# Will this change to a Trainium2 kernel pass its check?

The kernel runs 3 model parts in a row (ast, sdxl, stablelm) on the 8 cores of one Trainium2 chip. It is written with Tile and Bass and kept as a source tree under src/, which a build step joins into one file. The check builds it, runs it in the instruction-level simulator with the race detector on, and compares the outputs with a reference. The source before the change passes.

## The change

~~~diff
--- a/src/common/exchange.py
+++ b/src/common/exchange.py
@@ -47,12 +47,12 @@
                 if rank_of(arm) in idle:
                     self.nc.gpsimd.sem_inc(self.sent(name).sem, max(counts))
         self.sent(name).expect(counts.pop())
-    def spread(self, name, src, slot):
+    def spread(self, name, src, slot, eng):
         self.send(name, lambda me, to: [(src, slot(me))], distances=(2, 4, 6, 1), ends=lambda d: f"{name}{d}")
-        for arm in self.nc.vector.switch_core_id(n=ARMS):
-            self.nc.vector.tensor_copy(slot(rank_of(arm)), src).then_inc(self.k.dve.sem, 1)
-        self.k.dve.expect(1)
-        marks = [(self.k.dve, self.k.dve.at), self.got(f"{name}1", 1)]
+        copy, tally = (eng.tensor_copy, self.k.dve) if eng is self.nc.vector else (eng.copy, self.k.act)
+        for arm in eng.switch_core_id(n=ARMS):
+            copy(slot(rank_of(arm)), src).then_inc(tally.sem, 1)
+        marks = [(tally, tally.expect(1)), self.got(f"{name}1", 1)]
         for d in (2, 4, 6):
             tally, mark = self.got(f"{name}{d}", 1)
             marks.append((tally, mark))
--- a/src/sdxl/layer.py
+++ b/src/sdxl/layer.py
@@ -11,7 +11,7 @@
     qkv(k, p, y0, pieces)
     p.ones = zero_row(k, p.Q)
     gather()
-    attend(k, p, HEADS, window=53, gelu_next=False)
+    attend(k, p, HEADS, window=66, gelu_next=False)
     p.load_wide(k, ("b_co", "b_down"))
     memory.clear_q2(k, p)
     return out(k, p, y0)
--- a/src/stablelm/attention.py
+++ b/src/stablelm/attention.py
@@ -1,5 +1,6 @@
 from src.common.dims import ACTF, ALU, AXIS, BF16, HEAD, P, SCALE
 from src.stablelm.config import BLOCKS, HEADS, POSITIONS
+from src.stablelm.output import share_mix
 def scores(k, p, h):
     nc = k.nc
     for c, (first, n) in enumerate(BLOCKS):
@@ -95,6 +96,8 @@
             values(k, p, h - 1, e[h - 1])
         if h == 2:
             turn(k, p, 0)
+            share_mix(k, p, 0)
     values(k, p, HEADS - 1, e[HEADS - 1])
     turn(k, p, 1)
+    share_mix(k, p, 1)
 
--- a/src/stablelm/inputs.py
+++ b/src/stablelm/inputs.py
@@ -15,7 +15,7 @@
         tally.wait(nc.gpsimd, mark)
         tally.wait(nc.vector, mark)
     src = p.hT[:].rearrange("p c n -> p (c n)")
-    p.got["lm_h"] = ex.spread("lm_h", src, lambda r: p.hT_all[:, r].rearrange("p c n -> p (c n)"))
+    p.got["lm_h"] = ex.spread("lm_h", src, lambda r: p.hT_all[:, r].rearrange("p c n -> p (c n)"), nc.vector)
     k.stream.window(40, *p.got["lm_h"])
 def residual(k, p):
     nc, ex = k.nc, k.exchange
--- a/src/stablelm/layer.py
+++ b/src/stablelm/layer.py
@@ -2,7 +2,7 @@
 from src.stablelm.attention import attention
 from src.stablelm.heads import qkv
 from src.stablelm.inputs import residual, share
-from src.stablelm.output import project, share_mix
+from src.stablelm.output import project
 from src.stablelm.plan import nc_pool
 from src.stablelm.weights import add_biases, biases, scale
 def clear(k, p):
@@ -29,6 +29,5 @@
     qkv(k, p)
     k.act.wait(k.nc.tensor, k.act.at)
     attention(k, p)
-    share_mix(k, p)
     project(k, p)
 
--- a/src/stablelm/output.py
+++ b/src/stablelm/output.py
@@ -1,24 +1,27 @@
 from src.common.dims import ALU, CORES
 from src.stablelm.config import BLOCKS, OWN_COLS
-def share_mix(k, p):
-    nc, ex = k.nc, k.exchange
-    for eng in (nc.gpsimd, nc.vector):
+def share_mix(k, p, b):
+    nc = k.nc
+    for eng in (nc.gpsimd, nc.scalar):
         k.act.wait(eng, k.act.at)
-    k.warm(6, k.arena.banks[5])
-    src = p.mixT[:].rearrange("p b n -> p (b n)")
-    p.got["lm_mix"] = ex.spread("lm_mix", src, lambda r: p.mix_all[:, r].rearrange("p b n -> p (b n)"))
+    p.got["lm_mix", b] = k.exchange.spread(f"lm_mix{b}_", p.mixT[:, b, :], lambda r: p.mix_all[:, r, b, :], nc.scalar)
 def project(k, p):
     nc, ex = k.nc, k.exchange
-    k.exchange.reached(nc.tensor, p.got["lm_mix"], lambda: k.warm(12, k.arena.banks[5]))
+    k.warm(6, k.arena.banks[5])
+    for tally, mark in p.got["lm_mix", 0]:
+        tally.wait(nc.tensor, mark)
     tally, mark = p.got["lm_x"]
     tally.wait(nc.vector, mark)
     w = k.stream.use("lm_o")
     for t, (first, n) in enumerate(BLOCKS):
         bank = k.arena.banks[t]
         bank.claim(nc.tensor)
-        for c in range(2 * CORES):
-            lhsT = p.mix_all[:, c // 2, c % 2, first : first + n]
-            ins = nc.tensor.matmul(bank.ap[:n, :OWN_COLS], lhsT=lhsT, rhs=w[:, c, :], start=c == 0, stop=c == 2 * CORES - 1)
+        for b in range(2):
+            if (t, b) == (0, 1):
+                ex.reached(nc.tensor, p.got["lm_mix", 1], lambda: k.warm(6, k.arena.banks[5]))
+            for r in range(CORES):
+                lhsT, first_last = p.mix_all[:, r, b, first : first + n], ((b, r) == (0, 0), (b, r) == (1, CORES - 1))
+                ins = nc.tensor.matmul(bank.ap[:n, :OWN_COLS], lhsT=lhsT, rhs=w[:, 2 * r + b, :], start=first_last[0], stop=first_last[1])
         k.pe.wait(nc.vector, k.pe.tick(ins))
         m = k.dve.tick(nc.vector.tensor_tensor(p.y[:n, t, :], bank.ap[:n, :OWN_COLS], p.xres[:n, t, :], op=ALU.add))
         bank.give(k.dve)
~~~

## Review

The change splits the lm_mix spread into two halves, moves its local copy to the scalar engine, and widens an attend window from 53 to 66. The question here is how src/common/exchange.py sends, counts and waits for each name.

~~~text
$ cat -n src/common/exchange.py | sed -n '1,80p'
1	from concourse import bass
2	from src.common.chip import ARMS, ENGINES, FAR, NEAR, place_of, rank_of
3	from src.common.dims import CORES
4	from src.common.tally import Tally
5	PORTS = 32
6	class Exchange:
7	    def __init__(self, k):
8	        self.k, self.nc = k, k.nc
9	        self.arrivals, self.departures = {}, {}
10	    def arrived(self, name):
11	        if name not in self.arrivals:
12	            self.arrivals[name] = Tally(self.k.tc, f"arrived_{name}")
13	        return self.arrivals[name]
14	    def sent(self, name):
15	        if name not in self.departures:
16	            self.departures[name] = Tally(self.k.tc, f"sent_{name}")
17	        return self.departures[name]
18	    def send(self, name, plan, distances=range(CORES), ends=None):
19	        ends = ends or (lambda d: name)
20	        for d in distances:
21	            self.arrived(ends(d))
22	        counts, idle = set(), []
23	        for arm in self.nc.gpsimd.switch_core_id(n=ARMS):
24	            me = rank_of(arm)
25	            transfers = []
26	            for mask, group in ((NEAR, range(0, 4)), (FAR, range(4, 8))):
27	                pieces = []
28	                for d in distances:
29	                    if d not in group:
30	                        continue
31	                    moves = plan(me, me ^ d)
32	                    end = dict(write_sem=self.arrived(ends(d)).sem, **place_of(arm, me ^ d))
33	                    moves = [m for src, dst in moves for m in cut(src, dst)]
34	                    if mask == FAR:
35	                        moves = moves[len(moves) // 2 :] + moves[: len(moves) // 2]
36	                    pieces += [([src], [bass.Dst(dst, **end)]) for src, dst in moves]
37	                if pieces:
38	                    transfers.append(bass.RemoteDMATransfer(dma_engine_mask=mask, pieces=pieces))
39	            if transfers:
40	                self.nc.gpsimd.remote_dma_fused(transfers, local_sem=self.sent(name).sem)
41	                counts.add(ENGINES * len(transfers))
42	            else:
43	                idle.append(rank_of(arm))
44	        assert len(counts) == 1, (name, counts)
45	        if idle:
46	            for arm in self.nc.gpsimd.switch_core_id(n=ARMS):
47	                if rank_of(arm) in idle:
48	                    self.nc.gpsimd.sem_inc(self.sent(name).sem, max(counts))
49	        self.sent(name).expect(counts.pop())
50	    def spread(self, name, src, slot):
51	        self.send(name, lambda me, to: [(src, slot(me))], distances=(2, 4, 6, 1), ends=lambda d: f"{name}{d}")
52	        for arm in self.nc.vector.switch_core_id(n=ARMS):
53	            self.nc.vector.tensor_copy(slot(rank_of(arm)), src).then_inc(self.k.dve.sem, 1)
54	        self.k.dve.expect(1)
55	        marks = [(self.k.dve, self.k.dve.at), self.got(f"{name}1", 1)]
56	        for d in (2, 4, 6):
57	            tally, mark = self.got(f"{name}{d}", 1)
58	            marks.append((tally, mark))
59	            tally.wait(self.nc.gpsimd, mark)
60	            self.send(f"{name}_on", lambda me, to, d=d: [(slot(me ^ d), slot(me ^ d))], distances=(1,))
61	        return marks + [self.got(f"{name}_on", 3)]
62	    def reached(self, eng, marks, halfway):
63	        tally, mark = marks[2]
64	        tally.wait(eng, mark)
65	        halfway()
66	        for tally, mark in marks:
67	            tally.wait(eng, mark)
68	    def got(self, name, senders):
69	        return self.arrived(name), self.arrived(name).expect(ENGINES * senders)
70	    def drain(self, *names):
71	        for name, tally in self.departures.items():
72	            if not names or name in names:
73	                tally.wait(self.nc.gpsimd, tally.at)
74	def cut(src, dst):
75	    side = dst if "SB" in str(dst.space) else src
76	    first, n = side.start_partition(), side.shape[0]
77	    edges = [0] + [e for e in range(1, n) if (first + e) % PORTS == 0] + [n]
78	    return [(src[a:z], dst[a:z]) for a, z in zip(edges, edges[1:])]
~~~

Lines 50 to 61 show that spread sends to four distances, copies locally on the vector engine, waits on gpsimd and forwards under an _on name; drain filters by name. The question here is what expect returns and how a Tally waits.

~~~text
$ cat -n src/common/tally.py | sed -n '1,70p'
1	class Tally:
2	    def __init__(self, tc, name):
3	        self.sem = tc.alloc_semaphore(name)
4	        self.at = 0
5	        self.seen = {}
6	    def tick(self, ins, by=1):
7	        ins.then_inc(self.sem, by)
8	        self.at += by
9	        return self.at
10	    def expect(self, by):
11	        self.at += by
12	        return self.at
13	    def wait(self, eng, mark):
14	        if mark > self.seen.get(eng.engine, 0):
15	            eng.wait_ge(self.sem, mark)
16	            self.seen[eng.engine] = mark
17	class Slot:
18	    def __init__(self, ap):
19	        self.ap = ap
20	        self.credits = []
21	    def claim(self, eng):
22	        for tally, mark in self.credits:
23	            tally.wait(eng, mark)
24	        self.credits = []
25	    def give(self, tally, mark=None):
26	        self.credits.append((tally, tally.at if mark is None else mark))
~~~

src/common/tally.py lines 10 to 16 show expect returns the new total and wait skips marks already seen on an engine. The question here is what stands in turn in src/stablelm/attention.py, after which the two halves are now sent.

~~~text
$ cat -n src/stablelm/attention.py | sed -n '1,80p'
1	from src.common.dims import ACTF, ALU, AXIS, BF16, HEAD, P, SCALE
2	from src.stablelm.config import BLOCKS, HEADS, POSITIONS
3	def scores(k, p, h):
4	    nc = k.nc
5	    for c, (first, n) in enumerate(BLOCKS):
6	        bank = k.arena.banks[(3 * h + c) % 2]
7	        bank.claim(nc.tensor)
8	        last = first + n
9	        nc.tensor.matmul(bank.ap[:n, :last], lhsT=p.Q[:, h, first:last], rhs=p.K[:, h, :last], start=True, stop=False)
10	        ins = nc.tensor.matmul(bank.ap[:n, first:last], lhsT=k.ident[:n, :n], rhs=p.masks[:n, 0, :n], start=False, stop=True)
11	        k.pe.wait(nc.vector, k.pe.tick(ins))
12	        k.dve.tick(nc.vector.tensor_reduce(p.nmb[:n, h, c : c + 1], bank.ap[:n, :last], axis=AXIS.X, op=ALU.max, negate=True))
13	        bank.give(k.dve)
14	    return k.dve.at
15	def row(k, p, h, mark):
16	    nc = k.nc
17	    bank = k.arena.banks[7]
18	    k.dve.wait(nc.tensor, mark)
19	    bank.claim(nc.tensor)
20	    out = bank.ap[HEAD : HEAD + 1]
21	    for c, (first, n) in enumerate(BLOCKS):
22	        ins = nc.tensor.matmul(out[:, first : first + n], lhsT=p.nmb[:n, h, c : c + 1], rhs=k.ident[:n, :n], start=True, stop=True)
23	    k.pe.wait(nc.scalar, k.pe.tick(ins))
24	    m = k.act.tick(nc.scalar.copy(p.Q[HEAD : HEAD + 1, h, :POSITIONS], out[:, :POSITIONS]))
25	    bank.give(k.act)
26	    return m
27	def probs(k, p, h, mark):
28	    nc = k.nc
29	    k.act.wait(nc.tensor, mark)
30	    pt = p.PT[h % 2]
31	    for c, (first, n) in enumerate(BLOCKS):
32	        bank = k.arena.banks[2 + (3 * h + c) % 3]
33	        bank.claim(nc.tensor)
34	        last = first + n
35	        nc.tensor.matmul(bank.ap[:n, first:POSITIONS], lhsT=p.K[:, h, first:last], rhs=p.Q[:, h, first:POSITIONS], start=True, stop=False)
36	        ins = nc.tensor.matmul(bank.ap[:n, first:last], lhsT=k.ident[:n, :n], rhs=p.masks[:n, 1, :n], start=False, stop=True)
37	        k.pe.wait(nc.scalar, k.pe.tick(ins))
38	        if c == 0:
39	            pt.claim(nc.scalar)
40	        k.act.tick(nc.scalar.activation(pt.ap[:n, c, first:], bank.ap[:n, first:POSITIONS], ACTF.Exp, scale=SCALE))
41	        bank.give(k.act)
42	    return k.act.at
43	def values(k, p, h, mark):
44	    nc, width = k.nc, HEAD + 1
45	    k.act.wait(nc.tensor, mark)
46	    bank, pt = k.arena.banks[5 + h % 2], p.PT[h % 2]
47	    bank.claim(nc.tensor)
48	    for t, (first, n) in enumerate(BLOCKS):
49	        for c in range(t + 1):
50	            keys = BLOCKS[c][1]
51	            ins = nc.tensor.matmul(
52	                bank.ap[:n, t * width : (t + 1) * width], lhsT=pt.ap[:keys, c, first : first + n], rhs=p.V[:keys, c, h, :width], start=c == 0, stop=c == t
53	            )
54	    k.pe.wait(nc.vector, k.pe.tick(ins))
55	    pt.give(k.pe)
56	    src = bank.ap[:, : 3 * width].rearrange("t (b e) -> t b e", b=3)
57	    for rows, blocks in ((P, slice(0, 2)), (BLOCKS[2][1], slice(2, 3))):
58	        n = blocks.stop - blocks.start
59	        rec = p.recs[:rows, h % 2, blocks]
60	        k.dve.wait(nc.vector, k.dve.tick(nc.vector.reciprocal(rec, src[:rows, blocks, HEAD])))
61	        wide = rec.unsqueeze(2).to_broadcast([rows, n, HEAD])
62	        k.dve.tick(nc.vector.tensor_tensor(p.mix[:rows, blocks, h, :], src[:rows, blocks, :HEAD], wide, op=ALU.mult))
63	    bank.give(k.dve)
64	def turn(k, p, b):
65	    nc = k.nc
66	    k.dve.wait(nc.tensor, k.dve.at)
67	    bank = k.arena.banks[7]
68	    bank.claim(nc.tensor)
69	    out = bank.ap.bitcast(BF16)
70	    for c, (first, n) in enumerate(BLOCKS):
71	        src = p.mix[:n, c, 2 * b : 2 * b + 2, :].rearrange("t h e -> t (h e)")
72	        ins = nc.tensor.transpose(out[:, first : first + n], src, k.ident[:n, :n])
73	    k.pe.wait(nc.scalar, k.pe.tick(ins))
74	    k.act.tick(nc.scalar.copy(p.mixT[:, b, :], out[:, :POSITIONS]))
75	    bank.give(k.act)
76	def attention(k, p):
77	    nc = k.nc
78	    k.dve.wait(nc.tensor, p.sums[2])
79	    k.pool.wait(nc.tensor, k.pool.at)
80	    s, r, e = {}, {}, {}
~~~

src/stablelm/attention.py lines 64 to 75 put turn's transposes in bank 7 and show the scalar engine writing mixT for half b. The question here is what src/stablelm/layer.py places around attention and project, and where it drains.

~~~text
$ cat -n src/stablelm/layer.py | sed -n '1,40p'
1	from src.common.dims import HEAD
2	from src.stablelm.attention import attention
3	from src.stablelm.heads import qkv
4	from src.stablelm.inputs import residual, share
5	from src.stablelm.output import project, share_mix
6	from src.stablelm.plan import nc_pool
7	from src.stablelm.weights import add_biases, biases, scale
8	def clear(k, p):
9	    nc, pool = k.nc, nc_pool(k)
10	    k.pe.wait(nc.gpsimd, k.pe.at)
11	    pool(lambda: nc.gpsimd.memset(p.Q[:], 0.0))
12	    pool(lambda: nc.gpsimd.memset(p.K[:], 0.0))
13	    pool(lambda: nc.gpsimd.memset(p.K[HEAD : HEAD + 1], 1.0))
14	def norm(k, p, pieces):
15	    nc, ex = k.nc, k.exchange
16	    p.sums = []
17	    ex.drain()
18	    k.pe.wait(nc.gpsimd, k.pe.at)
19	    nc_pool(k)(lambda: nc.gpsimd.memset(p.V[:, :, :, HEAD], 1.0))
20	    drained = k.pool.at
21	    share(k, p, pieces)
22	    for eng in (nc.scalar, nc.vector):
23	        k.pool.wait(eng, drained)
24	    residual(k, p)
25	    add_biases(k, p, biases(k, p))
26	    p.scaled = scale(k, p, ("v",))
27	def rest(k, p):
28	    p.scaled |= scale(k, p, ("k", "q"))
29	    qkv(k, p)
30	    k.act.wait(k.nc.tensor, k.act.at)
31	    attention(k, p)
32	    share_mix(k, p)
33	    project(k, p)
~~~

The diff renames the exchange lm_mix into lm_mix0_ and lm_mix1_. The question here is which lines of src/ mention lm_mix, mix_all, mixT, drain, reached, spread or share_mix, so that every reader of the names is known.

~~~text
$ grep -rnE 'lm_mix|mix_all|mixT|drain\(|reached\(|spread\(|share_mix|_on"' src
src/sdxl/plan.py:37:        self.mixT = a.shared("mixT", [P, 3 * UNIT], BF16, tag="sdxl_mixT")
src/schedule.py:60:        k.exchange.drain()
src/common/arena.py:42:    mixT=(27904, 2304),
src/common/arena.py:67:    lm_mix_all=(13824, 10240),
src/common/arena.py:79:    lm_mix=(42944, 1536),
src/common/arena.py:80:    lm_mixT=(44480, 1280),
src/common/mlp.py:25:        ex.drain(*c.lands_on)
src/common/exchange.py:50:    def spread(self, name, src, slot):
src/common/exchange.py:60:            self.send(f"{name}_on", lambda me, to, d=d: [(slot(me ^ d), slot(me ^ d))], distances=(1,))
src/common/exchange.py:61:        return marks + [self.got(f"{name}_on", 3)]
src/common/exchange.py:62:    def reached(self, eng, marks, halfway):
src/common/exchange.py:70:    def drain(self, *names):
src/common/attend.py:9:        ex.drain("k", "q", "v")
src/common/attend.py:11:        ex.send("mix", mix_plan(heads, u, p.mixT, p.mix_in))
src/common/attend.py:25:        self.Q, self.K, self.V, self.mixT, self.PT, self.mixn = p.Q, p.K, p.V, p.mixT, p.PT, p.mixn
src/common/attend.py:153:        k.act.tick(nc.scalar.copy(self.mixT[rows, at : at + UNIT], out[:, :UNIT]))
src/common/heads.py:63:def mix_plan(h, unit, mixT, mix_in):
src/common/heads.py:70:        return [(mixT[h.mix_rows(slot), at : at + n], mix_in[rows_of(head), head // 2, first : first + n])]
src/ast/plan.py:40:        self.mixT = a.shared("mixT", [P, TOKENS], BF16, tag="ast_mixT")
src/stablelm/output.py:3:def share_mix(k, p):
src/stablelm/output.py:8:    src = p.mixT[:].rearrange("p b n -> p (b n)")
src/stablelm/output.py:9:    p.got["lm_mix"] = ex.spread("lm_mix", src, lambda r: p.mix_all[:, r].rearrange("p b n -> p (b n)"))
src/stablelm/output.py:12:    k.exchange.reached(nc.tensor, p.got["lm_mix"], lambda: k.warm(12, k.arena.banks[5]))
src/stablelm/output.py:20:            lhsT = p.mix_all[:, c // 2, c % 2, first : first + n]
src/stablelm/layer.py:5:from src.stablelm.output import project, share_mix
src/stablelm/layer.py:17:    ex.drain()
src/stablelm/layer.py:32:    share_mix(k, p)
src/stablelm/inputs.py:18:    p.got["lm_h"] = ex.spread("lm_h", src, lambda r: p.hT_all[:, r].rearrange("p c n -> p (c n)"))
src/stablelm/plan.py:32:        self.mix_all = a.shared("lm_mix_all", [P, CORES, 2, POSITIONS], BF16)
src/stablelm/plan.py:40:        self.mix = a.shared("lm_mix", [P, 3, HEADS, HEAD], BF16)
src/stablelm/plan.py:42:        self.mixT = a.shared("lm_mixT", [P, 2, POSITIONS], BF16)
src/stablelm/attention.py:74:    k.act.tick(nc.scalar.copy(p.mixT[:, b, :], out[:, :POSITIONS]))
src/stablelm/heads.py:23:    k.exchange.reached(nc.tensor, p.got["lm_h"], lambda: k.warm(5, banks[7]))
~~~

The diff changes an attend window from 53 to 66 in src/sdxl/layer.py. The question here is where window is defined and used across src/.

~~~text
$ grep -rnE window src
src/sdxl/self_attention.py:20:    k.stream.window(13, p.got["pair_a"])
src/sdxl/self_attention.py:33:    k.stream.window(39, (tally, mark))
src/sdxl/layer.py:14:    attend(k, p, HEADS, window=53, gelu_next=False)
src/sdxl/mlp.py:26:        windows=dict(die=73),
src/sdxl/mlp.py:32:    k.stream.window(17, (k.pe, k.pe.at))
src/sdxl/mlp.py:68:    k.stream.window(9, *got.values())
src/sdxl/cross_attention.py:112:    k.stream.window(39, (tally, mark))
src/schedule.py:27:        k.stream.window(2)
src/schedule.py:29:        k.stream.window(10)
src/schedule.py:41:            k.stream.window(8, h_arrived)
src/schedule.py:63:    print("loads outside the windows:", k.stream.late)
src/common/stream.py:44:    def window(self, kilobytes, *after):
src/common/mlp.py:8:    def __init__(self, layer, chunks, blocks, gated, bias, wide, norm, entry, windows):
src/common/mlp.py:10:        self.bias, self.wide, self.groups, self.norm, self.entry, self.windows = bias, wide, norm.groups, norm, entry, windows
src/common/mlp.py:45:        if c.windows.get(got):
src/common/mlp.py:46:            k.stream.window(c.windows[got], (tally, mark))
src/common/attend.py:4:def attend(k, p, heads, window, filler=None, gelu_next=True):
src/common/attend.py:7:    k.stream.window(window, p.got["v"])
src/ast/layer.py:19:        attend(k, p, HEADS, window=(22, 31)[i], filler=constants if i == 1 else None)
src/ast/mlp.py:16:        windows=dict(pair=35),
src/ast/attention.py:34:    k.stream.window(13, (tally, mark))
src/stablelm/inputs.py:19:    k.stream.window(40, *p.got["lm_h"])
~~~

The grep for lm_mix shows the layer's mix_all, mix and mixT placed in src/common/arena.py at lines 67, 79 and 80. The hazards are mix_all overlap, remote writes before a peer is ready, gpsimd blocking and stream window space. Which tensors share these bytes?

~~~text
$ cat -n src/common/arena.py | sed -n '1,80p'
1	from src.common.dims import BANK, BF16, F32, P
2	from src.common.tally import Slot
3	RING = 91 * 1024
4	KEPT = RING
5	KEPT_PLAN = dict(
6	    ident=(0, 256),
7	    cols=(256, 1024),
8	    wide=(1280, 9216),
9	    x=(10496, 5120),
10	    xb=(15616, 5120),
11	    xn=(20736, 2560),
12	    hT=(23296, 1920),
13	    mix_in=(25216, 1920),
14	    stats=(27136, 192),
15	    small=(27328, 64),
16	    nm2=(27392, 64),
17	    nmb=(27456, 64),
18	    recs=(27520, 64),
19	    onehot=(27584, 1024),
20	    nmc=(28608, 64),
21	    nmcT=(28672, 1152),
22	    kvc=(29824, 832),
23	    lm_tables=(30656, 512),
24	    lm_cos=(31168, 672),
25	    lm_sin=(31840, 672),
26	    lm_masks=(32512, 512),
27	    idle=(33024, 1024),
28	    lm_shift=(34048, 32),
29	    lm_bias=(34080, 32),
30	)
31	KEPT_BYTES = 34112
32	SHARED = KEPT + KEPT_BYTES
33	SHARED_PLAN = dict(
34	    qT=(0, 1920),
35	    kT=(1920, 1920),
36	    v=(3840, 2560),
37	    Q=(6400, 3840),
38	    K=(10240, 4608),
39	    V=(14848, 3840),
40	    PT0=(18688, 4608),
41	    PT1=(23296, 4608),
42	    mixT=(27904, 2304),
43	    mixn0=(30208, 384),
44	    mixn1=(30592, 384),
45	    scratch=(30976, 2304),
46	    KTc=(33280, 2560),
47	    Vs=(18688, 2560),
48	    Vc=(35840, 3840),
49	    sdxl_hT=(57600, 3840),
50	    mem=(62208, 4096),
51	    memT=(49920, 4096),
52	    q2=(21760, 3840),
53	    PTc=(39680, 3840),
54	    mix_tok=(27904, 2560),
55	    hT_all=(49920, 7680),
56	    sdxl_part=(21760, 7680),
57	    ast_hT=(39680, 2304),
58	    ast_hid=(41984, 4608),
59	    ast_part=(46592, 1536),
60	    ast_sums=(48128, 1536),
61	    sums_in=(39680, 10240),
62	    hid=(57600, 7680),
63	    act0=(65280, 768),
64	    act1=(66048, 768),
65	    lm_hT=(0, 7680),
66	    lm_xres=(12288, 1536),
67	    lm_mix_all=(13824, 10240),
68	    lm_q=(24064, 1344),
69	    lm_k=(25408, 1344),
70	    lm_t0=(26752, 1344),
71	    lm_t1=(28096, 1344),
72	    lm_spun0=(29440, 1344),
73	    lm_spun1=(30784, 1344),
74	    lm_Q=(32128, 2688),
75	    lm_K=(34816, 2688),
76	    lm_PT0=(37504, 1920),
77	    lm_PT1=(39424, 1920),
78	    lm_V=(41344, 1600),
79	    lm_mix=(42944, 1536),
80	    lm_mixT=(44480, 1280),
~~~

The grep for window points to src/common/stream.py line 44 and to src/schedule.py. The question here is how the stream places weight loads, which slots they take and what a window's kilobytes and marks order.

~~~text
$ cat -n src/common/stream.py | sed -n '1,80p'
1	from src.common.arena import RING
2	from src.common.chip import ARMS, rank_of
3	from src.common.dims import HEAD, P
4	from src.common.tally import Tally
5	STEP = 3200
6	AHEAD = 4
7	class Entry:
8	    def __init__(self, name, src, chunks, cols):
9	        self.name, self.src, self.chunks, self.cols = name, src, chunks, cols
10	        self.bytes = 2 * chunks * cols
11	        self.offset = self.ap = None
12	        self.marks = []
13	        self.freed = None
14	class HalfEntry(Entry):
15	    def __init__(self, name, w, chunks, heads):
16	        self.w, self.widths = w, [n * HEAD for _, n in heads.runs[0]]
17	        self.firsts = [[first * HEAD for first, _ in half] for half in heads.runs]
18	        super().__init__(name, None, chunks, sum(self.widths))
19	class Side:
20	    def __init__(self, name, emit, size):
21	        self.name, self.emit, self.bytes = name, emit, size
22	class Stream:
23	    def __init__(self, k):
24	        self.k, self.nc, self.eng = k, k.nc, k.nc.sync
25	        self.sems = [Tally(k.tc, f"load{i}") for i in range(2 * AHEAD)]
26	        self.queue, self.resident, self.by_name, self.late = [], [], {}, []
27	        self.head = 0
28	        self.steps = []
29	    def add(self, items):
30	        self.queue += items
31	        for e in items:
32	            assert e.name not in self.by_name, e.name
33	            self.by_name[e.name] = e
34	    def use(self, name, eng=None):
35	        e = self.by_name[name]
36	        while e.ap is None:
37	            self.late.append(self.queue[0].name)
38	            assert self._next(), f"{name}: the ring is too small for this order"
39	        for tally, mark in e.marks:
40	            tally.wait(eng or self.nc.tensor, mark)
41	        return e.ap
42	    def release(self, name, mark=None):
43	        self.by_name[name].freed = self.k.pe.at if mark is None else mark
44	    def window(self, kilobytes, *after):
45	        left = 1024 * kilobytes
46	        while self.queue and self.queue[0].bytes <= left:
47	            size = self.queue[0].bytes
48	            for tally, mark in after:
49	                tally.wait(self.eng, mark)
50	            if not self._next():
51	                return
52	            left -= size
53	    def _next(self):
54	        e = self.queue[0]
55	        if isinstance(e, Side):
56	            self.queue.pop(0)
57	            e.emit()
58	            return True
59	        at = self.head if self.head + e.bytes <= RING else 0
60	        over = [r for r in self.resident if r.offset < at + e.bytes and r.offset + r.bytes > at]
61	        if any(r.freed is None for r in over):
62	            return False
63	        self.queue.pop(0)
64	        for r in over:
65	            self.k.pe.wait(self.eng, r.freed)
66	        self.resident = [r for r in self.resident if r not in over] + [e]
67	        e.offset = at
68	        flat = self.k.arena.ring[:, at // 2 : at // 2 + e.bytes // 2]
69	        e.ap = flat.rearrange("p (c m) -> p c m", c=e.chunks)
70	        step = max(1, STEP // (2 * e.cols))
71	        for c in range(0, e.chunks, step):
72	            part = slice(c, min(c + step, e.chunks))
73	            if isinstance(e, HalfEntry):
74	                self._step(lambda rank: self._half(e, part, rank % 2), by_rank=True, loads=2)
75	            else:
76	                self._step(lambda rank: [(e.ap[:, part], e.src[:, part])])
77	        e.marks = self.steps[-AHEAD:]
78	        self.head = at + e.bytes
79	        return True
80	    def _half(self, e, part, half):
~~~

The grep for drain points to src/schedule.py line 60 and its windows to lines 27 to 63. The question here is the order in which the layers run and what the end of the kernel waits on.

~~~text
$ cat -n src/schedule.py | sed -n '1,70p'
1	from concourse import mybir
2	from src.ast import layer as ast
3	from src.ast import plan as ast_plan
4	from src.common.chip import rank_of
5	from src.common.consts import identity
6	from src.common.core import Core
7	from src.common.dims import BF16, TOKENS
8	from src.common.norm import NormBuffers
9	from src.common.section import hand_over, section
10	from src.sdxl import layer as sdxl
11	from src.sdxl import memory
12	from src.sdxl import plan as sdxl_plan
13	from src.stablelm import layer as lm
14	from src.stablelm import plan as lm_plan
15	from src.stablelm.config import BLOCKS
16	def run(tc, ins, outs):
17	    nc = tc.nc
18	    k = Core(tc, ins, outs)
19	    k.norm = NormBuffers(k)
20	    y0_all = nc.dram_tensor("y0_all", [TOKENS, 768], BF16)
21	    y1_all = nc.dram_tensor("y1_all", [TOKENS, 1280], BF16)
22	    a = ast_plan.Plan(k)
23	    s = sdxl_plan.Plan(k, a)
24	    q = lm_plan.Plan(k, s)
25	    with section(k, "ast"):
26	        k.stream.add(stream_order(k, a, s, q))
27	        k.stream.window(2)
28	        a.cols.load(nc.sync)
29	        k.stream.window(10)
30	        q.load_table(k)
31	        k.start_warm()
32	        identity(k)
33	        k.norm.start(k)
34	        memory.constants(k, s)
35	        def warm():
36	            k.warm(10, k.arena.banks[5])
37	        def constants():
38	            s.cols.turn(k.arena.banks[5])
39	            lm_plan.constants(k, q, *k.arena.banks[4:6])
40	        def more_loads(h_arrived):
41	            k.stream.window(8, h_arrived)
42	            s.cols.load(nc.sync)
43	            q.cols.load(nc.sync)
44	            q.load_angles(k)
45	        a.more_loads = more_loads
46	        pieces = ast.run(k, a, warm, constants, s)
47	    with section(k, "sdxl_attention", apart=(y0_all,), late=lambda: hand_over(k, y0_all, "y0", ranks=(0,))):
48	        pieces = sdxl.attention(k, s, a.y0, pieces, a.x_mark, lambda: ast.gather(k, a, y0_all))
49	    store(tc, outs[0], y0_all)
50	    with section(k, "sdxl"):
51	        pieces = sdxl.rest(k, s, pieces, lambda: lm.clear(k, q))
52	    with section(k, "lm_norm", apart=(y1_all,), late=lambda: hand_over(k, y1_all, "y1", ranks=(0,), eng=nc.sync)):
53	        lm.norm(k, q, pieces)
54	        sdxl.gather(k, s, y1_all)
55	    store(tc, outs[1], y1_all)
56	    with section(k, "lm", apart=q.rows):
57	        lm.rest(k, q)
58	        for t in range(3):
59	            hand_over(k, q.rows[t], f"lm_y{t}", ranks=(0,))
60	        k.exchange.drain()
61	    for (first, n), rows in zip(BLOCKS, q.rows):
62	        store(tc, outs[2][first : first + n, :], rows)
63	    print("loads outside the windows:", k.stream.late)
64	def stream_order(k, a, s, q):
65	    weights = sdxl_plan.weights(k)
66	    at = [e.name for e in weights].index("sdxl_o0")
67	    return a.items(k) + weights[:at] + s.memory_items(k) + weights[at:] + lm_plan.weights(k)
68	def store(tc, out, src):
69	    for arm in tc.SwitchCoreId([mybir.EngineType.SP]):
70	        if rank_of(arm) == 0:
~~~

src/common/stream.py lines 44 to 58 pop Side items and emit them inside a window, and src/schedule.py line 67 puts memory_items before sdxl_o0, so the window of 66 may emit them earlier. Which of these items are Side items?

~~~text
$ cat -n src/sdxl/plan.py | sed -n '1,80p'
1	from src.common.arena import KEPT, KEPT_PLAN, SHARED, SHARED_PLAN
2	from src.common.consts import Columns
3	from src.common.dims import BF16, F32, HEAD, OWN, P, UNIT
4	from src.common.stream import Entry, HalfEntry, Side, rows
5	from src.common.tally import Slot
6	from src.sdxl.config import CHUNKS, HEADS, MEM, MEM_CHUNKS, OWN_BLOCKS, OWN_KV, WIDTH
7	COLUMN_KEYS = ("g_a", "b_a", "g_c", "b_c", "g_m", "b_m", "b_gate", "b_up")
8	WIDE_KEYS = ("b_o", "b_co", "b_down")
9	def halves(k, key):
10	    w = k.ins[f"sdxl_w_{key}"]
11	    return [Entry(f"sdxl_{key}{i}", rows(w, 0, CHUNKS, 640 * i, 640), CHUNKS, 640) for i in range(2)]
12	def memory_weights(k):
13	    return [Entry(f"sdxl_{key}", rows(k.ins[f"sdxl_w_{key}"], 0, MEM_CHUNKS), MEM_CHUNKS, OWN_KV) for key in ("ck", "cv")]
14	def weights(k):
15	    out = [HalfEntry(f"sdxl_{key}", k.ins[f"sdxl_w_{key}"], CHUNKS, HEADS) for key in ("k", "q", "v")]
16	    for key in ("o", "cq", "co"):
17	        out += halves(k, key)
18	    for i in range(2):
19	        for key in ("gate", "up"):
20	            out.append(Entry(f"sdxl_{key}{i}", rows(k.ins[f"sdxl_w_{key}"], 0, CHUNKS, 640 * i, 640), CHUNKS, 640))
21	    out += [Entry(f"sdxl_down{i}", rows(k.ins["sdxl_w_down"], 5 * i, 5), 5, WIDTH) for i in range(2)]
22	    return out
23	class Plan:
24	    def __init__(self, k, ast):
25	        a = k.arena
26	        self.got = ast.got
27	        self.cols = self.columns(k)
28	        self.x = a.kept("x", [OWN, WIDTH], F32, tag="sdxl_x")
29	        self.xb = a.kept("xb", [OWN, WIDTH], F32, tag="sdxl_xb")
30	        self.y1 = a.kept("x", [OWN, WIDTH], BF16, tag="sdxl_y1")
31	        self.wide = a.kept("wide", [OWN, len(WIDE_KEYS), WIDTH], BF16, tag="sdxl_wide")
32	        self.h_pair, self.h_pair_read = a.shared("sdxl_hT", [P, 2, CHUNKS, OWN], BF16), None
33	        self.qT, self.kT = (a.shared(n, [P, CHUNKS // 2, 2 * OWN], BF16, tag=f"sdxl_{n}") for n in ("qT", "kT"))
34	        self.v = a.shared("v", [OWN, 2, WIDTH // 2], BF16, tag="sdxl_v")
35	        self.Q, self.K, self.V, self.PT, self.mixn, self.mix_in = ast.Q, ast.K, ast.V, ast.PT, ast.mixn, ast.mix_in
36	        self.maxima = ast.maxima
37	        self.mixT = a.shared("mixT", [P, 3 * UNIT], BF16, tag="sdxl_mixT")
38	        self.mem = a.shared("mem", [MEM, MEM_CHUNKS * P], BF16)
39	        self.memT = a.shared("memT", [P, MEM_CHUNKS, MEM], BF16)
40	        self.k_own = a.kept("kvc", [P, 2, MEM], BF16, tag="k_own")
41	        self.v_own = a.put("v_own", [MEM, OWN_KV], BF16, KEPT + KEPT_PLAN["kvc"][0] + 512)
42	        self.KTc = a.shared("KTc", [P, CHUNKS, MEM], BF16)
43	        self.Vs = a.shared("Vs", [MEM, WIDTH], BF16)
44	        self.Vc = a.shared("Vc", [MEM, 2 * CHUNKS, HEAD + 2], BF16)
45	        self.onehot = a.kept("onehot", [P, 4, P], BF16)
46	        self.q2 = a.shared("q2", [P, CHUNKS, 2, OWN], BF16)
47	        self.nmc = a.kept("nmc", [OWN, 2 * CHUNKS], BF16)
48	        self.nmcT = a.kept("nmcT", [P, 3, 2 * OWN], BF16)
49	        self.PTc = a.shared("PTc", [P, 2 * CHUNKS, OWN], BF16)
50	        self.mix_tok = a.shared("mix_tok", [OWN, 2 * CHUNKS, HEAD], BF16)
51	        self.rec = a.kept("stats", [OWN, 2 * CHUNKS], F32, tag="sdxl_rec")
52	        self.hT_all = a.shared("hT_all", [P, 4, CHUNKS, OWN], BF16)
53	        self.acts = [Slot(a.shared(f"act{i}", [P, UNIT], BF16)[:]) for i in range(2)]
54	        self.hid = a.shared("hid", [P, OWN_BLOCKS, 4 * OWN], BF16)
55	        self.part = a.shared("sdxl_part", [P, 3, WIDTH], BF16)
56	        self.sums_in = a.shared("sums_in", [OWN, 4, WIDTH], BF16)
57	    def wide_of(self, key):
58	        return self.wide[:, WIDE_KEYS.index(key), :]
59	    def columns(self, k):
60	        parts = [(key, k.ins[f"sdxl_{key}"][:]) for key in COLUMN_KEYS]
61	        return Columns(k, "sdxl", KEPT + KEPT_PLAN["cols"][0] + 480, parts, SHARED + SHARED_PLAN["scratch"][0] + 256)
62	    def memory_items(self, k):
63	        return [
64	            Side("mem", lambda: k.side("mem", self.mem[:], k.ins["sdxl_mem"][:, :]), 4096),
65	            *memory_weights(k),
66	        ]
67	    def load_wide(self, k, keys):
68	        k.dve.wait(k.nc.sync, k.dve.at)
69	        for key in keys:
70	            k.side(f"sdxl_{key}", self.wide_of(key), k.ins[f"sdxl_{key}"][:].partition_broadcast(OWN))
~~~

src/sdxl/plan.py lines 62 to 66 hold one Side item, mem. src/common/stream.py lines 59 to 66 refuse a load over an entry without a freed mark and otherwise wait for that mark. The question here is where every release, use and add of the stream in src/ stands.

~~~text
$ grep -rnE 'stream\.(release|use|add)|\.release\(|Entry\(|late' src
src/sdxl/mlp.py:43:                w = k.stream.use(f"sdxl_down{m // 5}")
src/sdxl/mlp.py:58:        k.stream.release(f"sdxl_down{i}")
src/sdxl/plan.py:11:    return [Entry(f"sdxl_{key}{i}", rows(w, 0, CHUNKS, 640 * i, 640), CHUNKS, 640) for i in range(2)]
src/sdxl/plan.py:13:    return [Entry(f"sdxl_{key}", rows(k.ins[f"sdxl_w_{key}"], 0, MEM_CHUNKS), MEM_CHUNKS, OWN_KV) for key in ("ck", "cv")]
src/sdxl/plan.py:15:    out = [HalfEntry(f"sdxl_{key}", k.ins[f"sdxl_w_{key}"], CHUNKS, HEADS) for key in ("k", "q", "v")]
src/sdxl/plan.py:20:            out.append(Entry(f"sdxl_{key}{i}", rows(k.ins[f"sdxl_w_{key}"], 0, CHUNKS, 640 * i, 640), CHUNKS, 640))
src/sdxl/plan.py:21:    out += [Entry(f"sdxl_down{i}", rows(k.ins["sdxl_w_down"], 5 * i, 5), 5, WIDTH) for i in range(2)]
src/sdxl/memory.py:38:    w = k.stream.use("sdxl_ck")
src/sdxl/memory.py:47:    k.stream.release("sdxl_ck", m)
src/sdxl/memory.py:54:    w = k.stream.use("sdxl_cv")
src/sdxl/memory.py:59:    k.stream.release("sdxl_cv", m)
src/sdxl/cross_attention.py:19:        w = k.stream.use(f"sdxl_cq{half}")
src/sdxl/cross_attention.py:24:        k.stream.release(f"sdxl_cq{half}", m)
src/schedule.py:26:        k.stream.add(stream_order(k, a, s, q))
src/schedule.py:47:    with section(k, "sdxl_attention", apart=(y0_all,), late=lambda: hand_over(k, y0_all, "y0", ranks=(0,))):
src/schedule.py:52:    with section(k, "lm_norm", apart=(y1_all,), late=lambda: hand_over(k, y1_all, "y1", ranks=(0,), eng=nc.sync)):
src/schedule.py:63:    print("loads outside the windows:", k.stream.late)
src/common/section.py:6:def section(k, name, apart=(), also=(), late=lambda: None):
src/common/section.py:18:        late()
src/common/stream.py:14:class HalfEntry(Entry):
src/common/stream.py:26:        self.queue, self.resident, self.by_name, self.late = [], [], {}, []
src/common/stream.py:37:            self.late.append(self.queue[0].name)
src/common/mlp.py:54:                w = k.stream.use(entry)
src/common/mlp.py:66:                    k.stream.release(entry, mark)
src/common/qkv.py:17:    w = k.stream.use(f"{s.layer}_v")
src/common/qkv.py:42:    k.stream.release(f"{s.layer}_v")
src/common/qkv.py:50:    w = k.stream.use(f"{s.layer}_{name}")
src/common/qkv.py:74:    k.stream.release(f"{s.layer}_{name}")
src/common/residual.py:6:        w = k.stream.use(f"{layer}{entry}")
src/common/residual.py:10:            k.stream.release(f"{layer}{entry}", m)
src/ast/mlp.py:25:        w = k.stream.use(f"ast{i}_down{m // CHUNKS}")
src/ast/mlp.py:48:        k.stream.release(f"ast{i}_down{j}", m)
src/ast/plan.py:22:        out += [HalfEntry(f"ast{i}_{key}", k.ins[f"ast_w_{key}"][i], CHUNKS, HEADS) for key in ("k", "q", "v")]
src/ast/plan.py:23:        out.append(Entry(f"ast{i}_o", rows(k.ins["ast_w_o"][i], 0, CHUNKS), CHUNKS, WIDTH))
src/ast/plan.py:25:        out += [Entry(f"ast{i}_up{j}", rows(up, 0, CHUNKS, WIDTH * j, WIDTH), CHUNKS, WIDTH) for j in range(2)]
src/ast/plan.py:26:        out += [Entry(f"ast{i}_down{j}", rows(down, CHUNKS * j, CHUNKS), CHUNKS, WIDTH) for j in range(2)]
src/stablelm/output.py:15:    w = k.stream.use("lm_o")
src/stablelm/plan.py:10:    return [Entry(f"lm_{key}", rows(k.ins[f"stablelm_w_{key}"], 0, CHUNKS), CHUNKS, OWN_COLS) for key in ("k", "q", "v", "o")]
src/stablelm/weights.py:9:        w = k.stream.use(f"lm_{name}")
src/stablelm/weights.py:25:        w = k.stream.use(f"lm_{name}", nc.vector)
(42 lines in all)
~~~

src/common/residual.py and src/common/qkv.py hold some of the releases; src/common/stream.py guards a load over a resident entry with that entry's freed mark. The question here is whether qkv.py lines 42 and 74 release after the last matmul has ticked.

~~~text
$ cat -n src/common/qkv.py | sed -n '1,76p'
1	from src.common.dims import ALU, OWN, P
2	from src.common.heads import k_plan, q_plan, v_plan
3	PAIR = 2 * OWN
4	class Split:
5	    def __init__(self, layer, heads, chunks, blocks, pieces, bias=None, v_bias=None):
6	        self.layer, self.heads, self.chunks, self.blocks, self.pieces = layer, heads, chunks, blocks, pieces
7	        self.bias, self.v_bias = bias, v_bias
8	def kqv(k, p, s):
9	    nc, banks = k.nc, k.arena.banks
10	    at = 0
11	    for name, out in (("k", p.kT), ("q", p.qT)):
12	        channel_blocks(k, p, s, name, out, [banks[(at + n) % 6] for n in range(len(s.blocks))])
13	        at += len(s.blocks)
14	        plan = k_plan(s.heads, p.kT, p.K) if name == "k" else q_plan(s.heads, p.qT, p.Q)
15	        k.exchange.send(name, plan)
16	        p.got[name] = k.exchange.got(name, 8)
17	    w = k.stream.use(f"{s.layer}_v")
18	    n = 0
19	    for group in range(2):
20	        for first, cols in s.pieces:
21	            bank = banks[(6 + n) % 8]
22	            bank.claim(nc.tensor)
23	            for c in range(s.chunks):
24	                ins = nc.tensor.matmul(
25	                    bank.ap[:OWN, :cols], lhsT=p.h_pair[:, group, c, :], rhs=w[:, c, first : first + cols], start=c == 0, stop=c == s.chunks - 1
26	                )
27	            m = k.pe.tick(ins)
28	            act = s.v_bias is None and n % 2 == 1
29	            eng, tally = (nc.scalar, k.act) if act else (nc.vector, k.dve)
30	            k.pe.wait(eng, m)
31	            if n < 2:
32	                k.exchange.sent("v").wait(eng, k.exchange.sent("v").at)
33	            dst, src = p.v[:, group, first : first + cols], bank.ap[:OWN, :cols]
34	            if act:
35	                k.act.tick(nc.scalar.copy(dst, src))
36	            elif s.v_bias is None:
37	                k.dve.tick(nc.vector.tensor_copy(dst, src))
38	            else:
39	                k.dve.tick(nc.vector.tensor_tensor(dst, src, s.v_bias(first, cols), op=ALU.add))
40	            bank.give(tally)
41	            n += 1
42	    k.stream.release(f"{s.layer}_v")
43	    p.h_pair_read = (k.pe, k.pe.at)
44	    k.dve.wait(nc.gpsimd, k.dve.at)
45	    k.act.wait(nc.gpsimd, k.act.at)
46	    k.exchange.send("v", v_plan(s.heads, p.v, p.V))
47	    p.got["v"] = k.exchange.got("v", 8)
48	def channel_blocks(k, p, s, name, out, banks):
49	    nc, first = k.nc, 0
50	    w = k.stream.use(f"{s.layer}_{name}")
51	    for n, bank in zip(s.blocks, banks):
52	        bank.claim(nc.tensor)
53	        for j in range(n):
54	            col = (first + j) * P
55	            dst = bank.ap[:, j * PAIR : (j + 1) * PAIR].rearrange("p (g n) -> p g n", g=2)
56	            for c in range(s.chunks):
57	                ins = nc.tensor.matmul(dst, lhsT=w[:, c, col : col + P], rhs=p.h_pair[:, :, c, :], start=c == 0, stop=c == s.chunks - 1)
58	        m = k.pe.tick(ins)
59	        act = s.bias is None and name == "q"
60	        eng, tally = (nc.scalar, k.act) if act else (nc.vector, k.dve)
61	        k.pe.wait(eng, m)
62	        if first == 0:
63	            k.exchange.sent(name).wait(eng, k.exchange.sent(name).at)
64	        dst, src = out[:, first : first + n, :], bank.ap[:, : n * PAIR].rearrange("p (j n) -> p j n", j=n)
65	        if act:
66	            k.act.tick(nc.scalar.copy(dst, src))
67	        elif s.bias is None:
68	            k.dve.tick(nc.vector.tensor_copy(dst, src))
69	        else:
70	            bias = s.bias(name, first, n).unsqueeze(2).to_broadcast([P, n, PAIR])
71	            k.dve.tick(nc.vector.tensor_tensor(dst, src, bias, op=ALU.add))
72	        bank.give(tally)
73	        first += n
74	    k.stream.release(f"{s.layer}_{name}")
75	    tally.wait(nc.gpsimd, tally.at)
~~~

qkv.py lines 27 and 58 tick the last matmul and lines 42 and 74 release after it, so a ring load waits for the last read. The spread of src/common/exchange.py makes seven tallies for each name, so one more name adds seven semaphores; the semaphore ceiling stays open. The question for the run is whether the changed kernel passes.

## Verdict

1. The change sends mix in two halves, the first after turn(0), copies locally on scalar, and widens one window to 66.
2. mixT: before, gpsimd and vector waited for act after both halves; now gpsimd and scalar wait for act after each half's copy (attention.py line 74). Turn(1) writes the other half, so no byte is shared.
3. mix_all: arena.py line 67 spans 13824 to 24064. The other lm tensors of lines 65 to 80 lie outside it. sdxl_part (21760) overlaps, but layer.py line 17 drains departures before lm_h is shared, and heads.py line 23 waits for lm_h.
4. Counts: each half has its own arrival names; the copy counts on act, in scalar order. project waits all marks of half 0, then reached waits all of half 1.
5. Bank 5: turn waits for dve (line 66) before the warm matmuls; accumulation lies in banks 0 to 2. Weight index 2r+b matches the old c.
6. Window: stream.py lines 59 to 65 refuse or wait on freed; qkv.py releases after its ticks (lines 27, 42, 58, 74). Ring offsets follow queue order, not time. The one Side of memory_items, mem, heads that list, so it likely moves nowhere.
7. Blocking: gpsimd waits for act in share_mix and, in spread, for the arrivals of distances 2, 4 and 6 before it forwards; likely no cycle.
8. Open: seven more semaphores, ceiling not seen; weighed as likely sufficient. This is the heaviest risk.

Forecast: passes.

## The check

~~~text
tile_stack_ast_sdxl_stablelm.py: 38 modules, 2190 lines
Relative error of output 0 in the simulator: 3.789e-03
Relative error of output 1 in the simulator: 4.636e-03
Relative error of output 2 in the simulator: 4.814e-03
1 passed
~~~

## What the pass rests on

The run passed, with relative errors between 3.789e-03 and 4.814e-03, so the open semaphore ceiling was not reached. The question here is how the changed src/stablelm/output.py spells the wait of project for the first half of mix.

~~~text
$ cat -n src/stablelm/output.py | sed -n '1,34p'
1	from src.common.dims import ALU, CORES
2	from src.stablelm.config import BLOCKS, OWN_COLS
3	def share_mix(k, p, b):
4	    nc = k.nc
5	    for eng in (nc.gpsimd, nc.scalar):
6	        k.act.wait(eng, k.act.at)
7	    p.got["lm_mix", b] = k.exchange.spread(f"lm_mix{b}_", p.mixT[:, b, :], lambda r: p.mix_all[:, r, b, :], nc.scalar)
8	def project(k, p):
9	    nc, ex = k.nc, k.exchange
10	    k.warm(6, k.arena.banks[5])
11	    for tally, mark in p.got["lm_mix", 0]:
12	        tally.wait(nc.tensor, mark)
13	    tally, mark = p.got["lm_x"]
14	    tally.wait(nc.vector, mark)
15	    w = k.stream.use("lm_o")
16	    for t, (first, n) in enumerate(BLOCKS):
17	        bank = k.arena.banks[t]
18	        bank.claim(nc.tensor)
19	        for b in range(2):
20	            if (t, b) == (0, 1):
21	                ex.reached(nc.tensor, p.got["lm_mix", 1], lambda: k.warm(6, k.arena.banks[5]))
22	            for r in range(CORES):
23	                lhsT, first_last = p.mix_all[:, r, b, first : first + n], ((b, r) == (0, 0), (b, r) == (1, CORES - 1))
24	                ins = nc.tensor.matmul(bank.ap[:n, :OWN_COLS], lhsT=lhsT, rhs=w[:, 2 * r + b, :], start=first_last[0], stop=first_last[1])
25	        k.pe.wait(nc.vector, k.pe.tick(ins))
26	        m = k.dve.tick(nc.vector.tensor_tensor(p.y[:n, t, :], bank.ap[:n, :OWN_COLS], p.xres[:n, t, :], op=ALU.add))
27	        bank.give(k.dve)
28	        k.dve.wait(nc.gpsimd, m)
29	        dst = lambda me: p.rows[t][:, OWN_COLS * me : OWN_COLS * (me + 1)]
30	        ex.send(f"lm_y{t}", lambda me, to: [(p.y[:n, t, :], dst(me))] if to == 0 else [])
31	        ex.got(f"lm_y{t}", CORES)
~~~

Lines 11 and 12 of src/stablelm/output.py hold the tensor engine until all marks of half 0 have come, and line 21 waits for half 1 alone. The question for this run is what the check reports when lines 11 and 12 are gone.

Lines 11 and 12 of src/stablelm/output.py go over the marks of half 0 of mix_all on the tensor engine: the local scalar copy, the arrivals of distances 1, 2, 4 and 6, and the forwards. At t equal to 0 the matmuls with b equal to 0 at line 24 read that half before line 21 waits for half 1. Without the wait the remote writes are not ordered with those reads, so the check should report a race between a write and a matmul read, or a read of bytes still written through another tensor if a piece is late.

~~~diff
--- a/src/stablelm/output.py
+++ b/src/stablelm/output.py
@@ -8,8 +8,6 @@
 def project(k, p):
     nc, ex = k.nc, k.exchange
     k.warm(6, k.arena.banks[5])
-    for tally, mark in p.got["lm_mix", 0]:
-        tally.wait(nc.tensor, mark)
     tally, mark = p.got["lm_x"]
     tally.wait(nc.vector, mark)
     w = k.stream.use("lm_o")
~~~

The kernel likely builds and the run should fail with a RaceCondition between a write into lm_mix_all and a matmul read of it; less likely, the message is "potentially conflicting with" because the bytes have not landed.

~~~text
tile_stack_ast_sdxl_stablelm.py: 38 modules, 2188 lines
E   concourse.bass_interp.WorkerFailure: Worker process crashed during simulation: 1 (exit code 1), 2 (exit code 1), 3 (exit code 1), 4 (exit code 1), 5 (exit code 1), 6 (exit code 1), 7 (exit code 1), 8 (exit code 1)
E   Worker 1 raised RuntimeError: Attempt to read data for sbuf tensor timed_kernel/lm_mix_all_168 (id: 81) accessed memory that's potentially conflicting with
E     - timed_kernel/V_111 (debug: Some(OpDebugInfo(OpDebugInfoData { op_name: None, tensorizer_id: None, filename: Some("tile_stack_ast_sdxl_stablelm.py"), lineno: Some(222), bass_funcname: Some("common_arena__Arena.put"), kernel_name: Some("test_tile_stack_ast_sdxl_stablelm:timed_kernel"), 
E    [len(self.mem_ids) = 101]
E   caused by RuntimeError: in instruction I-31203: OpDebugInfo(OpDebugInfoData { op_name: None, tensorizer_id: None, filename: Some("tile_stack_ast_sdxl_stablelm.py"), lineno: Some(1700), bass_funcname: Some("stablelm_output__project"), kernel_name: Some("test_tile_stack_ast_sdxl_stablelm:timed_kernel"), 
E   (The other workers' errors are in this exception's `raised`, and on stderr.)
1 failed
~~~

## Why

In src/stablelm/output.py, lines 11 and 12 have the tensor engine wait for the marks of half 0 of the mix spread before the matmuls at line 24 read that half of p.mix_all; line 21 does so for half 1. The changed kernel passed. Without lines 11 and 12 the run failed: a read of lm_mix_all in project met bytes of V_111, and src/common/arena.py line 39 places V inside the range of line 67. That run drops the marks of half 0 together, so it isolates none of them, and no run isolates the window of 66 or the copy on scalar.

The forecast for that run put a RaceCondition first; the printed failure was "potentially conflicting with".

Here, matmul reads of mix_all held where the tensor engine first waited for the marks of the data read, and failed where half 0's wait was gone.

Read before the verdict: src/common/exchange.py:1-80, src/common/tally.py:1-70, src/stablelm/attention.py:1-80, src/stablelm/layer.py:1-40, src/common/arena.py:1-80, src/common/stream.py:1-80, src/schedule.py:1-70, src/sdxl/plan.py:1-80, src/common/qkv.py:1-76.
